# Will this change to a Trainium2 kernel pass its check?

The kernel runs 3 model parts in a row (pythia1b, helium, granmoe) on the 8 cores of one Trainium2 chip. It is written with Tile and Bass and kept as a source tree under src/, which a build step joins into one file. The check builds it, runs it in the instruction-level simulator with the race detector on, and compares the outputs with a reference. The source before the change passes.

## The change

~~~diff
--- a/src/granmoe/plan.py
+++ b/src/granmoe/plan.py
@@ -19,7 +19,7 @@
     ("g_trig", "const", 3264, (P, 2, 32), BF16, "front", "final"),
     ("parity", "const", 2816, (P, PAIRS, 2, 2), F32, "front", "final"),
     ("pick_new", "const", 3008, (NEW + 1, P), BF16, "front", "final"),
-    ("g_x", "const", 3392, (P, TILES, PADDED), BF16, "gate_up", "decode"),
+    ("g_x", "const", 3392, (P, TILES, PADDED), BF16, "up", "decode"),
     ("g_sq", "w1", SMALL + 512, (P, TILES, SEQS), BF16, "hdown", "decode"),
     ("g_root", "w1", SMALL + 896, (P, SEQS), F32, "hdown", "decode"),
     ("g_mask", "w1", SMALL + 992, (P, PAIRS, 2, 2), F32, "hdown", "decode"),
@@ -30,7 +30,7 @@
     ("g_diff", "w1", SMALL + 1856, (P, LANES, 48), F32, "hdown", "decode"),
     ("g_p", "w1", SMALL + 2624, (P, LANES, 48), BF16, "hdown", "decode"),
     ("g_tmp", "w1", SMALL + 3008, (P, 3, 48), F32, "hdown", "decode"),
-    ("g_mix", "const", 3904, (P, 16, 2, 2), BF16, "gate_up", "decode"),
+    ("g_mix", "const", 3904, (P, 16, 2, 2), BF16, "up", "decode"),
     ("g_part", "w1", SMALL + 3584, (P, 256), BF16, "hdown", "decode"),
     ("g_rows", "w1", SMALL + 4096, (P, 256), F32, "hdown", "final"),
     ("g_out", "w1", SMALL + 5120, (P, 256), BF16, "hdown", "final"),
--- a/src/granmoe/prepare.py
+++ b/src/granmoe/prepare.py
@@ -35,11 +35,10 @@
 def clear_parts(k):
     k.hold(k.pool, k.gate_up_done, k.joined[-1], k.now("pool"))
     k.parts_cleared = k.done("pool", k.pool.memset(k.a["recv_z"], 0.0))
-def clear_new_value(k):
-    k.hold(k.pool, k.now("pool"))
-    k.value_cleared = k.settle("pool", k.pool.memset(k.a["v_past"][64 : NEW + 1, LANES - 1, :], 0.0))
 def sort_values(k, lanes):
-    k.hold(k.dve, k.loaded["v_stage"], k.value_cleared)
+    k.hold(k.dve, k.loaded["v_stage"])
+    if LANES - 1 in lanes:
+        k.settle("dve", k.dve.memset(k.a["v_past"][64 : NEW + 1, LANES - 1, :], 0.0))
     for lane in lanes:
         source = k.a["v_stage"].rearrange("p b (l e) -> p l b e", l=LANES)[:, lane]
         k.values_made = k.done("dve", k.dve.tensor_copy(k.a["v_past"][:ROWS, lane].rearrange("p (b e) -> p b e", b=SEQS), source))
--- a/src/helium/body.py
+++ b/src/helium/body.py
@@ -7,8 +7,7 @@
     k.act.preload_act_table_set("natural_log_exp_and_others")
     k.joined, k.squared = [None] * 7, [None, None]
     k.hold(k.act, arrival(k, "y"), sent(k, "part_b"))
-    k.hold(k.dve, arrival(k, "y"))
-    k.h_in_ready = [norm.scale_input(k, d) for d in range(16)]
+    k.h_in_ready += [norm.scale_input(k, d) for d in range(4, 16)]
     for half in range(2):
         norm.squares(k, half)
     for f in range(7):
@@ -18,6 +17,8 @@
             norm.root(k, 3)
             k.act.preload_act_table_set("silu_and_others")
         gate_up.join(k, f, banks, gated, upped)
+        if f == 1:
+            k.piece_b = rows_from_tiles(k, "own_b", "piece_b", 6, *k.folded_b)
         if f == FOLD_AT[0]:
             opened = finish.residual(k, 0, 4)
             k.hold(k.dve, arrival(k, "part_a"))
--- a/src/pythia1b/second.py
+++ b/src/pythia1b/second.py
@@ -1,5 +1,6 @@
-from src.common.fold import rows_from_tiles
+from src.common.exchange import arrival
 from src.granmoe import prepare
+from src.helium import norm
 from src.pythia1b import mlp
 BEFORE = 5
 KEY_BANKS = (4, 5, 6, 7)
@@ -14,8 +15,10 @@
 def down_first_half(k):
     for d in range(16):
         bank = d % 4
+        if d == 13:
+            k.hold(k.dve, arrival(k, "y"))
+            k.h_in_ready = [norm.scale_input(k, n) for n in range(4)]
         mlp.keep_part(k, d, "send_a", bank, mlp.down(k, d, 0, bank))
     k.parts_a = (k.now("act"), k.now("dve"))
     k.down_a_done = k.now("pe")
-    k.piece_b = rows_from_tiles(k, "own_b", "piece_b", 6, *k.folded_b)
 
--- a/src/schedule.py
+++ b/src/schedule.py
@@ -44,12 +44,14 @@
     k.stream.feed(h_load.gate(k) + h_load.up_low(k), k.k_filled)
     prompt.attention_and_up(k)
     k.hold(k.pool, k.softmax_done)
+    project.clear(k)
     prepare.fold_weights(k)
     exchange.signal(k, "folded", k.now("pool"))
     prompt.down_second_half(k)
     exchange.scatter_parts(k, "part_b", "send_b", "recv_b", *k.parts_b, arrival(k, "folded"))
     second.turn_keys(k)
     exchange.signal(k, "turned", k.keys_read)
+    prepare.repeat_keys(k)
     second.up_first_half(k, range(second.BEFORE))
     k.folded_b = finish.fold_on_pe(k, 1, "recv_b", "own_b", 4, arrival(k, "part_b"))
     exchange.gather(k, "y", exchange.flat(k.a["own_b"]), k.a["recv_y"], *k.folded_b, arrival(k, "turned"))
@@ -59,10 +61,6 @@
     k.stream.feed(g_load.past(k, "v_past", "v_stage") + g_load.output(k), k.down_a_done)
     exchange.scatter_parts(k, "part_a", "send_a", "recv_a", *k.parts_a)
 def layer_two(k):
-    k.hold(k.pool, k.down_a_done)
-    project.clear(k)
-    prepare.clear_new_value(k)
-    prepare.repeat_keys(k)
     h_body.gate_and_up(k)
     exchange.signal(k, "gated", k.gate_up_done, k.piece_a)
     rows_b = exchange.rows_job(k, "rows_b", "piece_b", "rows_b", k.piece_b, arrival(k, "part_a"))
~~~

## Review

The diff moves project.clear, prepare.repeat_keys, the first four norm.scale_input steps and rows_from_tiles for piece_b to other places, and drops the Pool hold on down_a_done. This look, from the hunk of src/schedule.py, is to show in what order each engine receives the work around the moved calls, and what waits stand next to them. Which holds come before the new places?

~~~text
$ cat -n src/schedule.py | sed -n '22,84p'
22	        k.hold(k.sp, arrival(k, "part_h1"))
23	        store.rows_landed(k, section, "rows_b", "rows_b")
24	        store.rows_landed(k, section, "rows_a", "rows_a")
25	    store.prompt_rows(k, 1, "rows_b")
26	    store.prompt_rows(k, 0, "rows_a")
27	    with k.open("final") as section:
28	        store.rows_landed(k, section, "rows_h", "rows_h")
29	        g_finish.fold(k, 1)
30	        exchange.all_sent(k)
31	    store.helium_rows(k)
32	    store.decoded(k)
33	def layer_one(k):
34	    vectors.load_gains(k)
35	    k.stream.feed(load.prompt(k))
36	    projections = load.projections(k)
37	    k.stream.feed(projections[:1], k.loaded["x0"])
38	    k.stream.feed(projections[1:2], k.loaded["x1"])
39	    k.stream.feed(projections[2:] + load.up(k))
40	    vectors.load_rest(k)
41	    k.stream.feed(load.out(k) + g_load.projections(k) + g_load.past(k, "k_past", "k_past"))
42	    prompt.front(k)
43	    prompt.projections(k)
44	    k.stream.feed(h_load.gate(k) + h_load.up_low(k), k.k_filled)
45	    prompt.attention_and_up(k)
46	    k.hold(k.pool, k.softmax_done)
47	    prepare.fold_weights(k)
48	    exchange.signal(k, "folded", k.now("pool"))
49	    prompt.down_second_half(k)
50	    exchange.scatter_parts(k, "part_b", "send_b", "recv_b", *k.parts_b, arrival(k, "folded"))
51	    second.turn_keys(k)
52	    exchange.signal(k, "turned", k.keys_read)
53	    second.up_first_half(k, range(second.BEFORE))
54	    k.folded_b = finish.fold_on_pe(k, 1, "recv_b", "own_b", 4, arrival(k, "part_b"))
55	    exchange.gather(k, "y", exchange.flat(k.a["own_b"]), k.a["recv_y"], *k.folded_b, arrival(k, "turned"))
56	    second.up_first_half(k, range(second.BEFORE, 8))
57	    k.stream.feed(h_load.up_high(k) + h_load.down(k), arrival(k, "y"), exchange.sent(k, "y"), k.up_done)
58	    second.down_first_half(k)
59	    k.stream.feed(g_load.past(k, "v_past", "v_stage") + g_load.output(k), k.down_a_done)
60	    exchange.scatter_parts(k, "part_a", "send_a", "recv_a", *k.parts_a)
61	def layer_two(k):
62	    k.hold(k.pool, k.down_a_done)
63	    project.clear(k)
64	    prepare.clear_new_value(k)
65	    prepare.repeat_keys(k)
66	    h_body.gate_and_up(k)
67	    exchange.signal(k, "gated", k.gate_up_done, k.piece_a)
68	    rows_b = exchange.rows_job(k, "rows_b", "piece_b", "rows_b", k.piece_b, arrival(k, "part_a"))
69	    rows_a = exchange.rows_job(k, "rows_a", "piece_a", "rows_a", k.piece_a)
70	    exchange.to_root(k, [rows_b, rows_a])
71	    prepare.clear_parts(k)
72	    k.shared = {}
73	    h_body.down_tiles(k, range(8))
74	    exchange.gather(k, "x", k.a["send_x"], k.a["recv_x"], *k.shared.values(), arrival(k, "gated"), k.parts_cleared)
75	    h_body.down_tiles(k, range(8, 16, 2))
76	    prepare.sort_values(k, (0, 1))
77	    exchange.scatter_lane(k, "part_h0", "send_h", 0, "recv_h0", *k.parts_h)
78	    h_body.down_tiles(k, range(9, 16, 2))
79	    prepare.sort_values(k, (2, 3))
80	    exchange.scatter_lane(k, "part_h1", "send_h", 1, "recv_h1", *k.parts_h)
81	def layer_three(k):
82	    g_body.decode(k)
83	    z = ("z", [(lambda rank: k.a["recv_z"][:, rank, :], k.a["g_part"])], (k.part_z,))
84	    exchange.to_root(k, [z, exchange.rows_job(k, "rows_h", "piece_h", "rows_h", k.piece_h)])
~~~

The Pool wait ahead of fold_weights is softmax_done (line 46); project.clear would follow it, repeat_keys would follow the "turned" signal, and down_a_done at line 62 goes. Hazards to settle: bytes written early by clear and repeat_keys, g_x and g_mix phases, v_past cleared without Pool's wait on down_a_done, semaphore counts. From the hunk of src/granmoe/plan.py: where do g_x, g_mix and their neighbours lie?

~~~text
$ cat -n src/granmoe/plan.py | sed -n '1,60p'
1	from src.common.arena import BF16, F32
2	from src.common.shapes import P
3	from src.granmoe.config import COLUMNS, HEAD, LANES, NEW, PADDED, PAIRS, ROWS, SEQS, TILES
4	SMALL = 8192
5	BUFFERS = [
6	    ("k_past", "act", 36864, (ROWS, SEQS, LANES * HEAD), BF16, "front", "up"),
7	    ("v_stage", "w3", 28672, (ROWS, SEQS, LANES * HEAD), BF16, "gate_up", "gate_up"),
8	    ("v_past", "w3", 16384, (NEW + 1, LANES, SEQS * HEAD), BF16, "gate_up", "decode"),
9	    ("g_wq", "act", 27648, (P, TILES, 2 * HEAD), BF16, "front", "up"),
10	    ("g_wk", "act", 29696, (P, TILES, HEAD), BF16, "front", "up"),
11	    ("g_wv", "act", 30720, (P, TILES, HEAD), BF16, "front", "up"),
12	    ("f_tmp", "act", 31744, (P, 2, TILES * HEAD), F32, "front", "up"),
13	    ("g_wo", "w2", 28672, (P, 2, 1024), BF16, "gate_up", "final"),
14	    ("keys_t", "act", 49152, (P, PAIRS, COLUMNS), BF16, "up", "decode"),
15	    ("f_q", "act", 57984, (P, TILES, 2, 2 * HEAD), BF16, "front", "decode"),
16	    ("f_k", "act", 62080, (P, TILES, 2 * HEAD), BF16, "front", "decode"),
17	    ("f_v", "act", 64128, (P, TILES, 2 * HEAD), BF16, "front", "decode"),
18	    ("recv_z", "w1", 45056, (P, 8, 256), BF16, "hdown", "final"),
19	    ("g_trig", "const", 3264, (P, 2, 32), BF16, "front", "final"),
20	    ("parity", "const", 2816, (P, PAIRS, 2, 2), F32, "front", "final"),
21	    ("pick_new", "const", 3008, (NEW + 1, P), BF16, "front", "final"),
22	    ("g_x", "const", 3392, (P, TILES, PADDED), BF16, "gate_up", "decode"),
23	    ("g_sq", "w1", SMALL + 512, (P, TILES, SEQS), BF16, "hdown", "decode"),
24	    ("g_root", "w1", SMALL + 896, (P, SEQS), F32, "hdown", "decode"),
25	    ("g_mask", "w1", SMALL + 992, (P, PAIRS, 2, 2), F32, "hdown", "decode"),
26	    ("g_q", "w1", SMALL + 1184, (P, PAIRS, 2, 2), BF16, "hdown", "decode"),
27	    ("g_ktmp", "w1", SMALL + 1280, (P, PAIRS, 2), F32, "hdown", "decode"),
28	    ("g_v", "w1", SMALL + 1376, (P, SEQS), F32, "hdown", "decode"),
29	    ("g_top", "w1", SMALL + 1472, (P, 2, 48), F32, "hdown", "decode"),
30	    ("g_diff", "w1", SMALL + 1856, (P, LANES, 48), F32, "hdown", "decode"),
31	    ("g_p", "w1", SMALL + 2624, (P, LANES, 48), BF16, "hdown", "decode"),
32	    ("g_tmp", "w1", SMALL + 3008, (P, 3, 48), F32, "hdown", "decode"),
33	    ("g_mix", "const", 3904, (P, 16, 2, 2), BF16, "gate_up", "decode"),
34	    ("g_part", "w1", SMALL + 3584, (P, 256), BF16, "hdown", "decode"),
35	    ("g_rows", "w1", SMALL + 4096, (P, 256), F32, "hdown", "final"),
36	    ("g_out", "w1", SMALL + 5120, (P, 256), BF16, "hdown", "final"),
37	]
~~~

Lines 22 and 33 place g_x at const 3392 and g_mix at const 3904; lines 8 and 14 place v_past in w3 from gate_up and keys_t in act from up. Lines 7-8 show v_stage directly above v_past. Open: const tiles alive in the newly claimed phase, and what keys_t and v_past displace. Which tiles in every plan carry region const, w3 or act, and which sizes and phases?

~~~text
$ grep -rnE '"(const|w3|act)", [0-9A-Z]|^(PHASES|ORDER|REGIONS)|"hdown",? *"|PADDED =|TILES =|SEQS =|LANES =|ROWS =|NEW =|HEAD =|COLUMNS =|PAIRS =' src
src/common/arena.py:6:PHASES = ("front", "qk", "attend", "up", "down_b", "down_a", "fold", "gate_up", "hdown", "decode", "final")
src/common/consts.py:9:    ("ident", "const", 1856, (P, P), BF16, "front", "final"),
src/common/consts.py:10:    ("ones", "const", 2112, (P, P), BF16, "front", "final"),
src/common/consts.py:11:    ("causal", "const", 2368, (P, P), BF16, "front", "final"),
src/common/consts.py:12:    ("turn", "const", 2624, (64, 64), BF16, "front", "final"),
src/common/consts.py:13:    ("eps", "const", 2752, (P, 1), F32, "front", "final"),
src/common/consts.py:14:    ("eps_ln", "const", 2784, (P, 1), F32, "front", "final"),
src/common/shapes.py:7:TILES = 16
src/pythia1b/norm.py:3:COLUMNS = 2048
src/pythia1b/config.py:2:HEAD = 256
src/pythia1b/config.py:6:HID_TILES = 8
src/pythia1b/config.py:7:ROWS = 3
src/pythia1b/config.py:8:LANES = 8
src/pythia1b/plan.py:11:    ("w_o", "w3", 0, (P, 2, 2048), BF16, "front", "down_a"),
src/pythia1b/plan.py:12:    ("w_down", "w3", 8192, (P, 8, 2048), BF16, "front", "down_a"),
src/pythia1b/plan.py:13:    ("hid", "act", 0, (P, 8, T), BF16, "attend", "down_a"),
src/pythia1b/plan.py:14:    ("q_t", "act", 6144, (P, 2, T), BF16, "qk", "attend"),
src/pythia1b/plan.py:15:    ("k_t", "act", 7680, (P, 2, T), BF16, "qk", "attend"),
src/pythia1b/plan.py:16:    ("junk", "act", 12288, (P, 2048), BF16, "front", "front"),
src/pythia1b/plan.py:17:    ("v_r", "act", 13824, (P, 3, OWN), BF16, "qk", "attend"),
src/pythia1b/plan.py:18:    ("probs", "act", 11520, (P, 3, T), BF16, "attend", "attend"),
src/pythia1b/plan.py:19:    ("probs_t", "act", 9216, (P, 3, T), BF16, "attend", "attend"),
src/pythia1b/plan.py:20:    ("mix_t", "act", 15360, (P, 2, T), BF16, "attend", "down_a"),
src/pythia1b/plan.py:21:    ("rope_tab", "act", 16896, (64, 2, T), BF16, "front", "attend"),
src/pythia1b/plan.py:22:    ("rope_tmp", "act", 18432, (64, 2, T), F32, "qk", "attend"),
src/pythia1b/plan.py:23:    ("send_b", "act", 21504, (P, TILES, HALF), BF16, "down_b", "fold"),
src/pythia1b/plan.py:24:    ("recv_b", "act", 27648, (P, 8, 2 * HALF), BF16, "down_b", "fold"),
src/pythia1b/plan.py:25:    ("send_a", "act", 6144, (P, TILES, HALF), BF16, "down_a", "gate_up"),
src/pythia1b/plan.py:26:    ("recv_a", "act", 33792, (P, 8, 2 * HALF), BF16, "down_b", "gate_up"),
src/pythia1b/plan.py:27:    ("own_b", "act", 12288, (P, 2, HALF), BF16, "fold", "hdown"),
src/pythia1b/plan.py:28:    ("own_a", "act", 13440, (P, 2, HALF), BF16, "fold", "gate_up"),
src/pythia1b/plan.py:29:    ("fold_tmp", "act", 20480, (P, HALF), F32, "fold", "gate_up"),
src/pythia1b/plan.py:30:    ("recv_y", "act", 39936, (P, 8, 2 * HALF), BF16, "down_b", "decode"),
src/pythia1b/plan.py:31:    ("piece_b", "act", 16896, (96, 2, OWN), BF16, "fold", "gate_up"),
src/pythia1b/plan.py:32:    ("piece_a", "act", 17920, (96, 2, OWN), BF16, "fold", "gate_up"),
src/pythia1b/plan.py:33:    ("x_own", "act", 66176, (96, 4, OWN), BF16, "front", "gate_up"),
src/pythia1b/plan.py:34:    ("rows_b", "w3", 0, (96, 2, 2048), BF16, "fold", "gate_up"),
src/pythia1b/plan.py:35:    ("rows_a", "w3", 8192, (96, 2, 2048), BF16, "fold", "gate_up"),
src/pythia1b/plan.py:36:    ("gains", "const", 0, (P, 88), F32, "front", "final"),
src/pythia1b/plan.py:37:    ("rows_ln", "const", 4096, (8, 1024), BF16, "front", "front"),
(104 lines in all)
~~~

The printed lines show the phase list and the pythia1b tiles (hid, send_b, recv_b, own_b, fold_tmp, recv_y, piece_b); the total was 104 lines, so the list was cut before src/helium and the complete list was not shown. From body.py in the diff, the helium tiles in act and const still need placing. Where does h_in lie, and from which phase?

~~~text
$ cat -n src/helium/plan.py | sed -n '1,50p'
1	from src.common.arena import BF16, F32
2	from src.common.shapes import HALF, OWN, P, TILES
3	from src.helium.config import HIDDEN
4	BUFFERS = [
5	    ("w_gate", "w1", 0, (P, 8, 2 * HIDDEN), BF16, "attend", "gate_up"),
6	    ("h_up_lo", "w1", 28160, (P, 5, 2 * HIDDEN), BF16, "attend", "gate_up"),
7	    ("h_up_hi", "w1", 49152, (P, 3, 2 * HIDDEN), BF16, "down_a", "gate_up"),
8	    ("h_down", "w2", 0, (P, 7, 2048), BF16, "down_a", "hdown"),
9	    ("h_sq", "act", 21504, (P, 8, 2, HALF), BF16, "gate_up", "gate_up"),
10	    ("h_in", "act", 27648, (P, TILES, HALF), BF16, "gate_up", "gate_up"),
11	    ("h_hid", "act", 0, (P, 7, HALF), BF16, "gate_up", "hdown"),
12	    ("h_root", "act", 2688, (P, HALF), F32, "gate_up", "gate_up"),
13	    ("h_tmp0", "act", 3456, (P, 2, HALF), F32, "gate_up", "gate_up"),
14	    ("h_tmp1", "act", 68224, (P, 2, HALF), F32, "gate_up", "gate_up"),
15	    ("send_h", "act", 21504, (P, TILES, HALF), BF16, "hdown", "decode"),
16	    ("send_x", "act", 69760, (P, 192), BF16, "hdown", "decode"),
17	    ("recv_h0", "act", 27648, (P, 8, HALF), BF16, "hdown", "decode"),
18	    ("recv_h1", "act", 30720, (P, 8, HALF), BF16, "hdown", "decode"),
19	    ("recv_x", "act", 33792, (P, 8, 192), BF16, "hdown", "decode"),
20	    ("own_h", "act", 6144, (P, 2, HALF), BF16, "hdown", "decode"),
21	    ("piece_h", "act", 6912, (96, 2, OWN), BF16, "hdown", "decode"),
22	    ("rows_h", "w1", 0, (96, 2, 2048), BF16, "hdown", "final"),
23	]
~~~

Line 10 puts h_in at act 27648 with phase gate_up, while recv_b (pythia1b/plan.py line 24) starts at the same byte and lives through fold; the diff leaves that phase and starts h_in in down_first_half. So hazard one is h_in over recv_b. From the prepare.py hunk next: which engine and waits do repeat_keys, turn-related steps and fold_weights carry, and what is settled?

~~~text
$ cat -n src/granmoe/prepare.py | sed -n '1,60p'
1	from src.common.consts import diagonal
2	from src.common.kit import ALU
3	from src.common.shapes import P
4	from src.granmoe.config import COLUMNS, HEAD, LANES, NEW, PAST, ROWS, SEQS, TILES
5	from src.pythia1b.plan import GAIN_G
6	GROUP = 3
7	def constants(k):
8	    parity, pick = k.a["parity"], k.a["pick_new"]
9	    k.settle("pool", k.pool.memset(parity, 0.0))
10	    k.settle("pool", k.pool.memset(parity[0:64, :, 0, :], 1.0))
11	    k.settle("pool", k.pool.memset(parity[64:128, :, 1, :], 1.0))
12	    k.settle("pool", k.pool.memset(pick, 0.0))
13	    k.settle("pool", diagonal(k, pick, NEW, 1.0, step=0))
14	def transpose_keys(k, group, bank):
15	    k.bank(bank)
16	    k.hold(k.pe, k.loaded["k_past"])
17	    out = k.a.bf16(bank, P, GROUP, LANES, ROWS)
18	    for g in range(GROUP):
19	        for lane in range(LANES):
20	            for parity in range(2):
21	                b = 2 * (group * GROUP + g) + parity
22	                keys = k.a["k_past"][:, b, HEAD * lane : HEAD * (lane + 1)]
23	                half = out[HEAD * parity : HEAD * (parity + 1), g, lane, :]
24	                last = k.pe.transpose(half, keys, k.a["ident"][:ROWS, :ROWS])
25	    k.keys_read = k.done("pe", last)
26	    return k.keys_read
27	def keep_keys(k, group, bank, transposed):
28	    k.hold(k.dve, transposed)
29	    pairs = k.a["keys_t"][:, group * GROUP : (group + 1) * GROUP, :PAST]
30	    k.keys_made = k.done("dve", k.dve.tensor_copy(pairs, k.a.bf16(bank, P, GROUP, PAST)))
31	    k.release(bank, k.keys_made)
32	def repeat_keys(k):
33	    k.hold(k.pool, k.keys_made)
34	    k.keys_repeated = k.done("pool", k.pool.tensor_copy(k.a["keys_t"][:, :, PAST:], k.a["keys_t"][:, :, : COLUMNS - PAST]))
35	def clear_parts(k):
36	    k.hold(k.pool, k.gate_up_done, k.joined[-1], k.now("pool"))
37	    k.parts_cleared = k.done("pool", k.pool.memset(k.a["recv_z"], 0.0))
38	def clear_new_value(k):
39	    k.hold(k.pool, k.now("pool"))
40	    k.value_cleared = k.settle("pool", k.pool.memset(k.a["v_past"][64 : NEW + 1, LANES - 1, :], 0.0))
41	def sort_values(k, lanes):
42	    k.hold(k.dve, k.loaded["v_stage"], k.value_cleared)
43	    for lane in lanes:
44	        source = k.a["v_stage"].rearrange("p b (l e) -> p l b e", l=LANES)[:, lane]
45	        k.values_made = k.done("dve", k.dve.tensor_copy(k.a["v_past"][:ROWS, lane].rearrange("p (b e) -> p b e", b=SEQS), source))
46	def _turned(k, w, out):
47	    by_cos, by_sin = (k.a["f_tmp"][:, n, :].rearrange("p (d h e) -> p d h e", d=TILES, h=2) for n in range(2))
48	    for n, product in enumerate((by_cos, by_sin)):
49	        trig = k.a["g_trig"][:, n, :].unsqueeze(1).unsqueeze(1).broadcast_to([P, TILES, 2, 32])
50	        last = k.pool.tensor_tensor(product, w.rearrange("p d (h e) -> p d h e", h=2), trig, ALU.mult)
51	    k.settle("pool", last)
52	    c, s = by_cos, by_sin
53	    k.pool.tensor_tensor(c[:, :, 0, :], c[:, :, 0, :], s[:, :, 1, :], ALU.subtract)
54	    k.settle("pool", k.pool.tensor_tensor(c[:, :, 1, :], c[:, :, 1, :], s[:, :, 0, :], ALU.add))
55	    k.hold(k.pool, _gained(k, k.a["f_tmp"][:, 0, :].rearrange("p (d m) -> p d m", d=TILES), out))
56	def _gained(k, w, out):
57	    gain = k.a["gains"][:, GAIN_G : GAIN_G + TILES].unsqueeze(2).broadcast_to([P, TILES, HEAD])
58	    for copy in range(2):
59	        last = k.pool.tensor_tensor(out[:, :, copy * HEAD : (copy + 1) * HEAD], w, gain, ALU.mult)
60	    return k.done("pool", last)
~~~

The helium plan answered where h_in lies. From the second.py hunk: what do turn_keys, up_first_half and down_first_half wait on, which banks do they use, and what stands on DVE around d equal to 13, where the wait for arrival of "y" is inserted?

~~~text
$ cat -n src/pythia1b/second.py | sed -n '1,40p'
1	from src.common.fold import rows_from_tiles
2	from src.granmoe import prepare
3	from src.pythia1b import mlp
4	BEFORE = 5
5	KEY_BANKS = (4, 5, 6, 7)
6	def turn_keys(k):
7	    transposed = [prepare.transpose_keys(k, group, bank) for group, bank in enumerate(KEY_BANKS)]
8	    for group, bank in enumerate(KEY_BANKS):
9	        prepare.keep_keys(k, group, bank, transposed[group])
10	def up_first_half(k, tiles):
11	    for f in tiles:
12	        mlp.gelu(k, f, 0, f % 4, mlp.up(k, f, 0, f % 4))
13	    k.up_done = k.now("pe")
14	def down_first_half(k):
15	    for d in range(16):
16	        bank = d % 4
17	        mlp.keep_part(k, d, "send_a", bank, mlp.down(k, d, 0, bank))
18	    k.parts_a = (k.now("act"), k.now("dve"))
19	    k.down_a_done = k.now("pe")
20	    k.piece_b = rows_from_tiles(k, "own_b", "piece_b", 6, *k.folded_b)
~~~

Those lines showed that repeat_keys waits for keys_made from DVE (line 33), sort_values then needs v_stage, and that the first list was cut at pythia1b/plan.py line 37. Hazards: h_in over recv_b, g_x and g_mix bytes in phase up, lost down_a_done, PE bank 6. What do project.clear and its readers touch, and does the plan file hold more const tiles?

~~~text
$ grep -rnE 'g_x"|g_mix"|"recv_b"|"h_in"|"keys_t"|def clear|value_cleared|keys_repeated|cleared|h_in_ready|piece_b|"rows_[a-z]+", "const"|folded_b|parts_b\b' src
src/schedule.py:50:    exchange.scatter_parts(k, "part_b", "send_b", "recv_b", *k.parts_b, arrival(k, "folded"))
src/schedule.py:54:    k.folded_b = finish.fold_on_pe(k, 1, "recv_b", "own_b", 4, arrival(k, "part_b"))
src/schedule.py:55:    exchange.gather(k, "y", exchange.flat(k.a["own_b"]), k.a["recv_y"], *k.folded_b, arrival(k, "turned"))
src/schedule.py:68:    rows_b = exchange.rows_job(k, "rows_b", "piece_b", "rows_b", k.piece_b, arrival(k, "part_a"))
src/schedule.py:74:    exchange.gather(k, "x", k.a["send_x"], k.a["recv_x"], *k.shared.values(), arrival(k, "gated"), k.parts_cleared)
src/pythia1b/plan.py:24:    ("recv_b", "act", 27648, (P, 8, 2 * HALF), BF16, "down_b", "fold"),
src/pythia1b/plan.py:31:    ("piece_b", "act", 16896, (96, 2, OWN), BF16, "fold", "gate_up"),
src/pythia1b/plan.py:37:    ("rows_ln", "const", 4096, (8, 1024), BF16, "front", "front"),
src/pythia1b/plan.py:38:    ("rows_rms", "const", 6144, (12, OWN), BF16, "front", "front"),
src/pythia1b/prompt.py:70:    k.parts_b = (k.now("act"), k.now("dve"))
src/pythia1b/second.py:20:    k.piece_b = rows_from_tiles(k, "own_b", "piece_b", 6, *k.folded_b)
src/granmoe/project.py:8:def clear(k):
src/granmoe/project.py:9:    k.pool.memset(k.a["g_x"], 0.0)
src/granmoe/project.py:10:    k.cleared = k.settle("pool", k.pool.memset(k.a["g_mix"], 0.0))
src/granmoe/project.py:19:    x = k.a["g_x"][:, :, :SEQS]
src/granmoe/project.py:20:    k.hold(k.dve, k.done("pe", last), k.cleared)
src/granmoe/project.py:43:            last = k.pe.matmul(out[:, slot, :], w[:, d, :], k.a["g_x"][:, d, :SEQS], start=d == 0, stop=d == TILES - 1)
src/granmoe/project.py:49:    k.hold(k.dve, k.keys_repeated)
src/granmoe/project.py:52:    k.key_ready = k.done("dve", k.dve.tensor_tensor(k.a["keys_t"][:, :, PAST], k.a["g_ktmp"][:, :, 0], k.a["g_ktmp"][:, :, 1], ALU.add))
src/granmoe/plan.py:14:    ("keys_t", "act", 49152, (P, PAIRS, COLUMNS), BF16, "up", "decode"),
src/granmoe/plan.py:22:    ("g_x", "const", 3392, (P, TILES, PADDED), BF16, "gate_up", "decode"),
src/granmoe/plan.py:33:    ("g_mix", "const", 3904, (P, 16, 2, 2), BF16, "gate_up", "decode"),
src/granmoe/finish.py:11:            last = k.pe.transpose(out[PADDED * i : PADDED * (i + 1), j, :], k.a["g_x"][:, 2 * i + j, :], k.a["ident"])
src/granmoe/prepare.py:29:    pairs = k.a["keys_t"][:, group * GROUP : (group + 1) * GROUP, :PAST]
src/granmoe/prepare.py:34:    k.keys_repeated = k.done("pool", k.pool.tensor_copy(k.a["keys_t"][:, :, PAST:], k.a["keys_t"][:, :, : COLUMNS - PAST]))
src/granmoe/prepare.py:35:def clear_parts(k):
src/granmoe/prepare.py:37:    k.parts_cleared = k.done("pool", k.pool.memset(k.a["recv_z"], 0.0))
src/granmoe/prepare.py:38:def clear_new_value(k):
src/granmoe/prepare.py:40:    k.value_cleared = k.settle("pool", k.pool.memset(k.a["v_past"][64 : NEW + 1, LANES - 1, :], 0.0))
src/granmoe/prepare.py:42:    k.hold(k.dve, k.loaded["v_stage"], k.value_cleared)
src/granmoe/attend.py:16:            keys = k.a["keys_t"][:, pair, ROWS * lane : ROWS * lane + P]
src/granmoe/attend.py:63:    mixed = k.a["g_mix"][:, :PAIRS].rearrange("p r a g -> p (r a g)")
src/granmoe/attend.py:71:            weights = k.a["g_mix"][:, :, :, g].rearrange("p r a -> p (r a)")
src/helium/body.py:11:    k.h_in_ready = [norm.scale_input(k, d) for d in range(16)]
src/helium/norm.py:9:    return k.done("dve", k.dve.tensor_scalar(k.a["h_in"][:, d, :], y, gain, None, ALU.mult))
src/helium/plan.py:10:    ("h_in", "act", 27648, (P, TILES, HALF), BF16, "gate_up", "gate_up"),
src/helium/gate_up.py:17:        k.hold(k.pe, k.h_in_ready[d], loaded)
src/helium/gate_up.py:18:        last = k.pe.matmul(out, w[:, 128 * f : 128 * f + rows], k.a["h_in"][:, d, :], start=d == 0, stop=d == TILES - 1)
~~~

The second.py lines answered the banks: transposes use 4 to 7, down_first_half uses 0 to 3, rows_from_tiles is given 6. From the phase tuple at src/common/arena.py line 6: how does the arena place two tiles on the same bytes, does it reject overlapping phases, and when does a tile become the owner of its bytes, which decides h_in against recv_b?

~~~text
$ cat -n src/common/arena.py | sed -n '1,70p'
1	import math
2	from contextlib import contextmanager
3	from concourse import mybir
4	BF16, F32 = mybir.dt.bfloat16, mybir.dt.float32
5	WIDTH = {BF16: 2, F32: 4}
6	PHASES = ("front", "qk", "attend", "up", "down_b", "down_a", "fold", "gate_up", "hdown", "decode", "final")
7	ZONES = {"const": (0, 7168), "w1": (7168, 61440), "w2": (68608, 32768), "w3": (101376, 40960), "act": (142336, 70400)}
8	TOTAL = 212736
9	BANKS = 8
10	class Buffer:
11	    def __init__(self, name, zone, offset, shape, dtype, first, last):
12	        self.name, self.shape, self.dtype = name, shape, dtype
13	        self.bytes = math.prod(shape[1:]) * WIDTH[dtype]
14	        self.start = ZONES[zone][0] + offset
15	        self.span = range(PHASES.index(first), PHASES.index(last) + 1)
16	        assert offset % 32 == 0 and offset + self.bytes <= ZONES[zone][1], f"{name}: does not fit its zone"
17	    def clashes(self, other):
18	        bytes_meet = self.start < other.start + other.bytes and other.start < self.start + self.bytes
19	        return bytes_meet and self.span.start < other.span.stop and other.span.start < self.span.stop
20	class Arena:
21	    def __init__(self, nc, base, banks, plans):
22	        self.nc, self.base, self.bank = nc, base, banks
23	        self.buffers = {}
24	        for plan in plans:
25	            for row in plan:
26	                new = Buffer(*row)
27	                assert new.name not in self.buffers, f"{new.name}: placed twice"
28	                for old in self.buffers.values():
29	                    assert not new.clashes(old), f"{new.name} and {old.name} share bytes in one phase"
30	                self.buffers[new.name] = new
31	        self.tensors, self.touched = {}, set()
32	    def __getitem__(self, name):
33	        self.touched.add(name)
34	        return self.whole(name)
35	    def whole(self, name):
36	        if name.startswith("bank"):
37	            return self.bank[int(name[4:])][:, :]
38	        if name not in self.tensors:
39	            b = self.buffers[name]
40	            self.tensors[name] = self.nc.alloc_sbuf_tensor_at(name, list(b.shape), b.dtype, offset=self.base + b.start)
41	        return self.tensors[name][tuple(slice(None) for _ in self.buffers[name].shape)]
42	    def f32(self, bank, parts, *dims):
43	        self.touched.add(f"bank{bank}")
44	        flat = self.bank[bank][:parts, : math.prod(dims)]
45	        return _shaped(flat, dims)
46	    def bf16(self, bank, parts, *dims):
47	        self.touched.add(f"bank{bank}")
48	        n = math.prod(dims)
49	        flat = self.bank[bank][:parts, : (n + 1) // 2].bitcast(BF16)
50	        return _shaped(flat[:, :n], dims)
51	def _shaped(flat, dims):
52	    if len(dims) == 1:
53	        return flat
54	    names = "abcd"[: len(dims)]
55	    pattern = f"p ({' '.join(names)}) -> p {' '.join(names)}"
56	    return flat.rearrange(pattern, **dict(zip(names[1:], dims[1:])))
57	@contextmanager
58	def open_arena(nc, plans):
59	    from contextlib import ExitStack
60	    with ExitStack() as stack:
61	        base = -(-nc.sbuf_base // 32) * 32
62	        stack.enter_context(nc.sbuf_tensor("arena_slab", [128, TOTAL // 4], F32))
63	        banks = [stack.enter_context(nc.psum_tensor(f"bank{b}", [128, 512], F32)) for b in range(BANKS)]
64	        yield Arena(nc, base, banks, plans)
~~~

The assertion at arena.py lines 28-29 compares declared spans, so g_x and g_mix in up meet no printed const tile (g_trig below, rows_ln at 4096 in front), while h_in stays declared gate_up, so only waits guard it. From the body.py hunk, rows_from_tiles on bank 6 moves beside gate_up. Which banks do the gate, up, norm and fold steps take, and in what order?

~~~text
$ grep -rnE 'bank|hold\(|release|FOLD_AT|def (gate|norm|root|squares|scale|join|start)|for f|for d|if f|y = |gain =|BANK|rows_from|k.act.preload|norm\.' src/helium
src/helium/down.py:4:def product(k, d, bank, hidden):
src/helium/down.py:7:        k.bank(bank)
src/helium/down.py:8:    out = k.a.f32(bank, P, HALF)
src/helium/down.py:9:    for f in hidden:
src/helium/down.py:10:        k.hold(k.pe, k.loaded[f"h_down{f // 3}"], k.joined[f])
src/helium/down.py:15:def keep_part(k, d, bank, filled):
src/helium/down.py:16:    engine, name = (k.dve, "dve") if bank % 2 else (k.act, "act")
src/helium/down.py:17:    copy = k.dve.tensor_copy if bank % 2 else k.act.copy
src/helium/down.py:18:    out = k.a.f32(bank, P, HALF)
src/helium/down.py:19:    k.hold(engine, filled)
src/helium/down.py:23:    k.release(bank, kept)
src/helium/body.py:2:from src.common.fold import rows_from_tiles
src/helium/body.py:5:FOLD_AT = (4, 5)
src/helium/body.py:6:def gate_and_up(k):
src/helium/body.py:7:    k.act.preload_act_table_set("natural_log_exp_and_others")
src/helium/body.py:9:    k.hold(k.act, arrival(k, "y"), sent(k, "part_b"))
src/helium/body.py:10:    k.hold(k.dve, arrival(k, "y"))
src/helium/body.py:11:    k.h_in_ready = [norm.scale_input(k, d) for d in range(16)]
src/helium/body.py:13:        norm.squares(k, half)
src/helium/body.py:14:    for f in range(7):
src/helium/body.py:15:        banks = (2 * (f % 2), 2 * (f % 2) + 1)
src/helium/body.py:16:        gated, upped = gate_up.product(k, "w_gate", f, banks[0]), gate_up.product(k, "h_up", f, banks[1])
src/helium/body.py:17:        if f == 0:
src/helium/body.py:18:            norm.root(k, 3)
src/helium/body.py:19:            k.act.preload_act_table_set("silu_and_others")
src/helium/body.py:20:        gate_up.join(k, f, banks, gated, upped)
src/helium/body.py:21:        if f == FOLD_AT[0]:
src/helium/body.py:23:            k.hold(k.dve, arrival(k, "part_a"))
src/helium/body.py:24:        if f in FOLD_AT:
src/helium/body.py:25:            folded = finish.fold_lane(k, FOLD_AT.index(f), "recv_a", "own_a", 4, opened)
src/helium/body.py:26:    k.piece_a = rows_from_tiles(k, "own_a", "piece_a", 4, folded)
src/helium/body.py:30:        k.hold(engine, sent(k, "part_b"))
src/helium/body.py:31:    banks = {d: 4 + n % 4 for n, d in enumerate(tiles)}
src/helium/body.py:32:    if 0 in banks:
src/helium/body.py:33:        for d in (0, 1):
src/helium/body.py:34:            down.product(k, d, banks[d], range(6))
src/helium/body.py:35:    for d in tiles:
src/helium/body.py:36:        down.keep_part(k, d, banks[d], down.product(k, d, banks[d], range(6, 7) if d < 2 else range(7)))
src/helium/norm.py:6:def scale_input(k, d):
src/helium/norm.py:8:    y, gain = k.a["recv_y"][:, i, j * HALF : (j + 1) * HALF], k.a["gains"][:, GAIN_H + d : GAIN_H + d + 1]
(71 lines in all)
~~~

The lines showed gate and up on banks 0 to 3 (body.py line 15), root on 3, the lane folds and piece_a on 4, down on 4 to 7, so bank 6 at f 1 has no printed rival there; the list of 71 was cut at 40. From arrival in the second.py hunk: does arrival of "y" imply this core's fold of recv_b ended, and which queue issues gather, so that nothing blocks in a ring?

~~~text
$ cat -n src/common/exchange.py | sed -n '1,80p'
1	from concourse.libnrt import PhysicalAddress
2	from concourse.replica_groups import get_dma_mask_from_physical, logical_to_physical_core_id
3	from src.common.order import Mark
4	from src.common.shapes import CORES, OWN
5	NODE_CORES = 128
6	class Port:
7	    def __init__(self, k, name):
8	        self.arrived, self.sent = (k.tc.alloc_semaphore(f"{kind}_{name}") for kind in ("arrived", "sent"))
9	        self.total, self.to_root = 0, False
10	def _open(k, name, after):
11	    port = k.ports[name] = Port(k, name)
12	    k.hold(k.pool, *after)
13	    return port
14	def _send(k, name, out, in_, after, **pattern):
15	    port = _open(k, name, after)
16	    inst = k.pool.remote_dma_broadcast_einops(out, in_, port.arrived, port.sent, **pattern)
17	    port.total = inst.ins.remote_sem_inc()
18	def to_root(k, jobs):
19	    ports = [Port(k, name) for name, _, _ in jobs]
20	    for arm in k.pool.switch_core_id(n=NODE_CORES):
21	        rank = arm.logical % CORES
22	        root = PhysicalAddress.from_phys(logical_to_physical_core_id(arm.logical - rank))
23	        mask = get_dma_mask_from_physical(arm.pa.phys, root.phys)
24	        for port, (_, transfers, after) in zip(ports, jobs):
25	            for mark in after:
26	                k.pool.wait_ge(mark.sem, mark.value)
27	            for to, source in transfers:
28	                k.pool.remote_dma(to(rank), source, port.arrived, port.sent, root.pnc, root.rid, mask)
29	            if rank:
30	                k.pool.sem_inc(port.arrived, sum(_engines(r) for r in range(CORES)) * len(transfers))
31	        for port, (_, transfers, _) in zip(ports, jobs):
32	            k.pool.wait_ge(port.sent, _engines(rank) * len(transfers))
33	        assert mask.bit_count() == _engines(rank)
34	    for port, (name, transfers, _) in zip(ports, jobs):
35	        port.total = sum(_engines(r) for r in range(CORES)) * len(transfers)
36	        port.to_root = True
37	        k.ports[name] = port
38	def all_sent(k):
39	    for name, port in k.ports.items():
40	        if not port.to_root:
41	            k.hold(k.pool, sent(k, name))
42	def _engines(rank):
43	    return 16 if rank < CORES // 2 else 8
44	def arrival(k, name):
45	    return Mark(k.ports[name].arrived, k.ports[name].total, None)
46	def sent(k, name):
47	    return Mark(k.ports[name].sent, k.pool.remote_dma_broadcast_local_sem_inc, None)
48	def signal(k, name, *after):
49	    port = _open(k, name, after)
50	    inst = k.pool.remote_sem_update_broadcast(port.arrived, port.sent)
51	    port.total = inst.ins.remote_sem_inc()
52	def flat(ap):
53	    return ap.rearrange("p a b -> p (a b)")
54	def scatter_parts(k, name, send, recv, *after):
55	    _send(k, name, k.a[recv], flat(k.a[send]), after, rearrange="R p (S f) -> S p R f")
56	def scatter_lane(k, name, send, lane, recv, *after):
57	    tiles = k.a[send].rearrange("p (i j) t -> p j i t", j=2)[:, lane]
58	    _send(k, name, k.a[recv], tiles, after, rearrange="R p S t -> S p R t")
59	def gather(k, name, mine, every, *after):
60	    _send(k, name, every, mine, after, repeat="R p f -> S p R f")
61	def rows_job(k, name, piece, rows, *after):
62	    def half(n):
63	        return lambda rank: k.a[rows][:, n, rank * OWN : (rank + 1) * OWN]
64	    return name, [(half(n), k.a[piece][:, n, :]) for n in range(2)], after
~~~

Yes on y: gather waits in Pool for folded_b (exchange.py line 12, schedule.py line 55) and arrival asks for the whole port.total (exchange.py lines 17 and 45); the sends are issued on Pool (line 16), so repeat_keys now stands ahead of that gather, waiting on keys_made. From ALU's import in prepare.py, src/common/kit.py: how do hold, settle, done, now and bank work, and does a section boundary reset marks?

~~~text
$ cat -n src/common/kit.py | sed -n '1,80p'
1	from concourse import mybir
2	from src.common.order import ENGINES, Bank, Count, Section, hold
3	from src.common.stream import Stream
4	ALU = mybir.AluOpType
5	ACT = mybir.ActivationFunctionType
6	class Kit:
7	    def __init__(self, tc, arena, ins, outs):
8	        self.tc, self.nc, self.a, self.ins, self.outs = tc, tc.nc, arena, ins, outs
9	        self.pe, self.act, self.dve = tc.nc.tensor, tc.nc.scalar, tc.nc.vector
10	        self.pool, self.sp = tc.nc.gpsimd, tc.nc.sync
11	        self.counts = {name: Count(self, "count_" + name) for name in ENGINES}
12	        self.banks = [Bank(b) for b in range(8)]
13	        self.section, self.seen = None, {}
14	        self.stream = Stream(self)
15	        self.small = {name: Count(self, "small_" + name, step=16) for name in ("gains", "rest")}
16	        self.loaded, self.ports = {}, {}
17	    def all_counts(self):
18	        return [*self.counts.values(), *self.stream.slots, *self.small.values()]
19	    def open(self, name, ends=("pe", "act", "dve")):
20	        return Section(self, name, ends)
21	    def hold(self, engine, *marks):
22	        hold(self, engine, marks)
23	    def done(self, engine, inst):
24	        return self.counts[engine].mark(inst)
25	    def settle(self, engine, inst):
26	        mark = self.done(engine, inst)
27	        self.hold(getattr(self, engine), mark)
28	        return mark
29	    def now(self, engine):
30	        return self.counts[engine].now()
31	    def bank(self, number):
32	        self.hold(self.pe, *self.banks[number].free)
33	        self.banks[number].free = ()
34	    def release(self, number, *marks):
35	        self.banks[number].free += marks
~~~

hold, settle, done and now delegate to Count and hold in src/common/order.py (kit.py line 2), and bank makes PE wait on earlier releases (lines 31-35); no reset was shown there. Marks from layer_one are now waited for in later layers (h_in_ready, folded_b, keys_repeated). From that import: do Section, Count or hold skip, reset or reorder waits, so that an h_in write could escape the wait for "y"?

~~~text
$ cat -n src/common/order.py | sed -n '1,80p'
1	from typing import NamedTuple
2	ENGINES = ("pe", "act", "dve", "pool", "sp")
3	class Mark(NamedTuple):
4	    sem: object
5	    value: int
6	    section: str | None
7	class Count:
8	    def __init__(self, k, name, step=1):
9	        self.k, self.sem, self.step, self.value = k, k.tc.alloc_semaphore(name), step, 0
10	    def mark(self, inst):
11	        inst.then_inc(self.sem, self.step)
12	        self.value += self.step
13	        return self.now()
14	    def now(self):
15	        return Mark(self.sem, self.value, self.k.section.name)
16	class Bank:
17	    def __init__(self, number):
18	        self.number, self.free = number, ()
19	class Section:
20	    def __init__(self, k, name, ends):
21	        self.k, self.name, self.ends, self.finished = k, name, ends, {}
22	    def finish(self, names, *marks):
23	        for name in names.split():
24	            self.finished[name] = marks
25	    def __enter__(self):
26	        k = self.k
27	        assert k.section is None
28	        k.section, k.seen = self, {}
29	        for count in k.all_counts():
30	            count.value = 0
31	        for bank in k.banks:
32	            bank.free = ()
33	        k.a.touched.clear()
34	        k.loaded.clear()
35	        self.done = {}
36	        k.tc.no_sync_barrier()
37	        self.critical = k.tc.tile_critical(name=self.name, done=self.done)
38	        self.critical.__enter__()
39	        return self
40	    def __exit__(self, kind, value, trace):
41	        k = self.k
42	        if kind is None:
43	            self.list_done()
44	        k.section = None
45	        stop = self.critical.__exit__(kind, value, trace)
46	        if kind is None:
47	            k.tc.no_sync_barrier()
48	        return stop
49	    def list_done(self):
50	        k = self.k
51	        ends = [k.counts[name].now() for name in self.ends if k.counts[name].value]
52	        lists = {(m.sem, m.value): [] for marks in self.finished.values() for m in marks}
53	        free = {f"bank{b.number}": b.free for b in k.banks}
54	        for name in sorted(k.a.touched):
55	            marks = self.finished.get(name) or free.get(name) or ends
56	            for mark in marks:
57	                assert mark.section == self.name, f"{name}: finished at a mark of section {mark.section}"
58	                lists.setdefault((mark.sem, mark.value), []).append(k.a.whole(name))
59	        for c in k.all_counts():
60	            if c.value:
61	                lists.setdefault((c.sem, c.value), [])
62	        self.done.update(lists)
63	def hold(k, engine, marks):
64	    for mark in marks:
65	        if mark is None:
66	            continue
67	        assert mark.section in (None, k.section.name), f"a mark of section {mark.section} is waited for in {k.section.name}"
68	        key = (id(engine), id(mark.sem))
69	        if k.seen.get(key, 0) < mark.value:
70	            engine.wait_ge(mark.sem, mark.value)
71	            k.seen[key] = mark.value
~~~

Order.py showed that hold emits a wait unless the same engine already waited for that value (lines 64-71), that counts reset at section entry, and that layer_one and layer_two share a section, since down_a_done is a mark from one held in the other. Unread: rows_from_tiles, fold_on_pe and Stream. Does the changed kernel pass the build, the race detector and the comparison?

## Verdict

1. The change moves project.clear and repeat_keys earlier on Pool, four h_in writes to d 13, piece_b to f 1, and the v_past clearing to DVE.
2. h_in over recv_b (both act 27648; helium/plan.py line 10, pythia1b/plan.py line 24) weighs most. The arena check ignores it, because h_in stays declared gate_up. The new DVE wait for "y" orders it: gather holds folded_b in Pool (exchange.py line 12, schedule.py line 55). That folded_b follows the PE reads is likely; fold_on_pe was not read.
3. g_x and g_mix: no printed const tile shares their bytes, and the plan now says up, so the assertion holds.
4. keys_t: repeat_keys keeps its wait on keys_made (prepare.py line 33), which comes from DVE work ahead of the "y" wait, so Pool reaches the gather and no ring appears.
5. v_past over w_down: Pool's down_a_done guarded it. Now the v_stage load does, fed behind down_a_done (schedule.py line 59). Stream was not read, so this stays open, though v_stage overlays w_down itself. The memset settles before the lane 3 copy.
6. Bank 6: the printed gate and up steps use 0 to 3, the folds 4, and down 4 to 7 later. rows_from_tiles was not read, so its release stays open, likely harmless.
7. Marks cross layers inside one section (order.py line 67; old down_a_done did so). The outcome is likely a pass.

Forecast: passes.

## The check

~~~text
tile_stack_pythia1b_helium_granmoe.py: 41 modules, 1444 lines
Relative error of output 0 in the simulator: 4.123e-03
Relative error of output 1 in the simulator: 4.886e-03
Relative error of output 2 in the simulator: 4.886e-03
1 passed
~~~

## What the pass rests on

The check answered the question: the changed kernel passed, with relative errors 4.123e-03, 4.886e-03 and 4.886e-03. The wait on arrival of "y" at d 13 in second.py is what orders the first four reads of recv_y after the gather. Without it, and with the DVE wait in body.py already gone, does the check fail, and through the race detector or the read check?

The DVE wait on arrival of "y" before the first scale_input makes sure that recv_y is complete before DVE reads it. Whether h_in over recv_b also depends on it was not settled by what was read. The diff removed the DVE wait in gate_and_up, so this is the wait left for the scaling. Without it the reads of recv_y have no order after the remote writes of gather "y". By d 13 the data has likely landed in time, so the failure should be an unordered access and not stale bytes.

~~~diff
--- a/src/pythia1b/second.py
+++ b/src/pythia1b/second.py
@@ -16,7 +16,6 @@
     for d in range(16):
         bank = d % 4
         if d == 13:
-            k.hold(k.dve, arrival(k, "y"))
             k.h_in_ready = [norm.scale_input(k, n) for n in range(4)]
         mlp.keep_part(k, d, "send_a", bank, mlp.down(k, d, 0, bank))
     k.parts_a = (k.now("act"), k.now("dve"))
~~~

Data race: the race detector likely reports RaceCondition between a DVE read of recv_y in scale_input and the remote write of gather "y". If the data arrives later than d 13, a bad read on recv_y instead.

~~~text
tile_stack_pythia1b_helium_granmoe.py: 41 modules, 1443 lines
E   concourse.bass_interp.WorkerRaceCondition: Worker process crashed during simulation: 1 (exit code 1), 2 (exit code 1), 3 (exit code 1), 4 (exit code 1), 5 (exit code 1), 6 (exit code 1), 7 (exit code 1), 8 (exit code 1)
E   Worker 1 raised bass_rust.RaceCondition: Multi-core race on timed_kernel/recv_y_1383: prior op issued by core 0, current op issued by core 0 (detected on core 0)
E   READ(timed_kernel/recv_y_1383) without proper synchronization with prior op WRITE(timed_kernel/recv_y_1383) that updates arrived_y to 2, but this READ only waited on arrived_y >= 0.
E   Prior Instruction I-1387 :  PL RemoteDMABroadcastHostgenTriggerAnt wait:S[arrived_turned]>=16 out=[dt.bfloat16@timed_kernel/recv_y_1383_set:[[3072, 128], [1, 3072]]] in=[dt.bfloat16@timed_kernel/own_b_1370_set:[[384, 128], [1, 384]]] contiguous_bytes=768 remote_sem=122 remote_sem_name=arrived_y local_sem_update=SyncUpdate(sync_type='semaphore', id=123, ant_name='sent_y', update_mode='sem-add-imm', update_value=16, update_reg=None) src_stride_d=0 src_stride_i=262144 src_stride_j=0 dst_stride_s=768 dst_stride_i=262144 dst_stride_j=0 dim_i=128 dim_j=1 dst_shared=False cce=0 cce_dtype=0 replica_group_size=8 port_peer_only=False  layer=timed_kernel
E   Current Instruction I-1629 : DVE TensorScalarPtr out=[dt.bfloat16@timed_kernel/h_in_1628_set:[[3072, 128], [1, 192]]] in=[dt.bfloat16@timed_kernel/recv_y_1383_set:[[3072, 128], [1, 192]], dt.float32@timed_kernel/gains_319_set+64:[[88, 128], [1, 1]]] op0=AluOpType.mult reverse0=False op1=AluOpType.bypass reverse1=False apply_transpose=False is_tensor_scalar_addr=False is_scalar_tensor_tensor=False is_tensor_tensor_scan=False negate_second_output=False  update:S[count_dve]++1 layer=timed_kernel
E   Prior WRITE AP: PhysicalAccessPattern(ap=[[3072, 128], [1, 384]], offset=0, dtype=dt.bfloat16, dynamic_ap_info=None, memref='timed_kernel/recv_y_1383', memsetref='timed_kernel/recv_y_1383_set', shape_register=None, bass_ap=None)
E   Current READ AP: PhysicalAccessPattern(ap=[[3072, 128], [1, 192]], offset=0, dtype=dt.bfloat16, dynamic_ap_info=None, memref='timed_kernel/recv_y_1383', memsetref='timed_kernel/recv_y_1383_set', shape_register=None, bass_ap=None)
E   Shadow view of prior WRITE:1153
E   Shadow view of current READ:1171
E   Prior Instruction Traceback:
E     File "test_sim_stack_pythia1b_helium_granmoe.py", line 1161, in test_tile_stack_pythia1b_helium_granmoe
E       _rtest()
E     File "test_sim_stack_pythia1b_helium_granmoe.py", line 867, in test_tile_stack_pythia1b_helium_granmoe
E       _ret = tile_stack_pythia1b_helium_granmoe_kernel(tc, ins, outs)
E     File "src/main.py:24, in tile_stack_pythia1b_helium_granmoe_kernel
E       schedule__run(k)
E     File "src/schedule.py:15, in schedule__run
E       schedule__layer_one(k)
E     File "src/schedule.py:57, in schedule__layer_one
E       common_exchange__gather(k, "y", common_exchange__flat(k.a["own_b"]), k.a["recv_y"], *k.folded_b, common_exchange__arrival(k, "turned"))
E     File "src/common/exchange.py:60, in common_exchange__gather
E       common_exchange___send(k, name, every, mine, after, repeat="R p f -> S p R f")
E     File "src/common/exchange.py:16, in common_exchange___send
E       inst = k.pool.remote_dma_broadcast_einops(out, in_, port.arrived, port.sent, **pattern)
E     File "concourse/bass.py", line 830, in remote_dma_broadcast_einops
E   Current Instruction Traceback:
E     File "test_sim_stack_pythia1b_helium_granmoe.py", line 1161, in test_tile_stack_pythia1b_helium_granmoe
E       _rtest()
E     File "test_sim_stack_pythia1b_helium_granmoe.py", line 867, in test_tile_stack_pythia1b_helium_granmoe
E       _ret = tile_stack_pythia1b_helium_granmoe_kernel(tc, ins, outs)
E     File "src/main.py:24, in tile_stack_pythia1b_helium_granmoe_kernel
E       schedule__run(k)
E     File "src/schedule.py:15, in schedule__run
E       schedule__layer_one(k)
E     File "src/schedule.py:60, in schedule__layer_one
E       pythia1b_second__down_first_half(k)
E     File "src/pythia1b/second.py:19, in pythia1b_second__down_first_half
E       k.h_in_ready = [helium_norm__scale_input(k, n) for n in range(4)]
E     File "src/helium/norm.py:9, in helium_norm__scale_input
E       return k.done("dve", k.dve.tensor_scalar(k.a["h_in"][:, d, :], y, gain, None, common_kit__ALU.mult))
E   caused by RuntimeError: in instruction I-1629: OpDebugInfo(OpDebugInfoData { op_name: None, tensorizer_id: None, filename: Some("tile_stack_pythia1b_helium_granmoe.py"), lineno: Some(1109), bass_funcname: Some("helium_norm__scale_input"), kernel_name: Some("test_tile_stack_pythia1b_helium_granmoe:timed_kernel"), 
E   (The other workers' errors are in this exception's `raised`, and on stderr.)
1 failed
~~~

## Why

In the changed src/pythia1b/second.py, DVE waits at d 13 for arrival of "y" and then runs the first four scale_input steps, which read recv_y and write h_in. Removing that one wait turned the pass into a RaceCondition on recv_y: the DVE read had waited only for arrived_y >= 0, while the prior write by gather "y" updates arrived_y to 2. The runs do not isolate whether h_in over recv_b, both at act 27648, depends on this wait, nor what orders the earlier repeat_keys, the v_past memset on DVE or piece_b on bank 6. In the source before the change and in the version that passed, DVE waited for arrival of "y" before its first scale_input; with the wait at d 13 removed, the race detector reported the read of recv_y.

Read before the verdict: src/schedule.py:22-84, src/granmoe/plan.py:1-60, src/helium/plan.py:1-50, src/granmoe/prepare.py:1-60, src/pythia1b/second.py:1-40, src/common/arena.py:1-70, src/common/exchange.py:1-80, src/common/kit.py:1-80, src/common/order.py:1-80.
